# Will this change to a Trainium2 kernel pass its check?

The kernel runs 3 model parts in a row (nemotron, olmoe, olmo) on the 8 cores of one Trainium2 chip. It is written with Tile and Bass and kept as a source tree under src/, which a build step joins into one file. The check builds it, runs it in the instruction-level simulator with the race detector on, and compares the outputs with a reference. The source before the change passes.

## The change

~~~diff
--- a/src/common/arena.py
+++ b/src/common/arena.py
@@ -1,10 +1,12 @@
 from src.common.base import SIZE
+from src.common.stages import ORDER
 KB = 1024
 BANK = 2 * KB
 CONST = (0, 15 * KB)
 SCRATCH = (15 * KB, 8 * KB)
 ACTS = (23 * KB, 36 * KB)
 WEIGHTS = (59 * KB, 148 * KB)
+LENT = (23 * KB + 19200, 32768 - 19200, "MOE_DOWN3")
 def width(shape, dtype):
     n = SIZE[dtype]
     for d in shape[1:]:
@@ -14,7 +16,8 @@
     def __init__(self, tc, sbuf, psum):
         self.tc, self.sbuf, self.psum = tc, sbuf, psum
         self.next_const, self.next_scratch = CONST[0], SCRATCH[0]
-        self.held = [(WEIGHTS[0], WEIGHTS[0] + WEIGHTS[1], -1)]
+        lent, size, stage = LENT
+        self.held = [(lent, lent + size, ORDER[stage]), (WEIGHTS[0], sum(WEIGHTS), -1)]
     def const(self, name, shape, dtype):
         at = self.next_const
         self.next_const += width(shape, dtype)
@@ -31,11 +34,11 @@
     def weight(self, name, shape, dtype, last, done):
         size, best = width(shape, dtype), None
         for i, (start, _, _) in enumerate(self.held):
-            j, free = i, -1
-            while j < len(self.held) and self.held[j][0] < start + size:
-                free = max(free, self.held[j][2])
+            j, end, free = i, start, -1
+            while j < len(self.held) and self.held[j][0] == end < start + size:
+                end, free = self.held[j][1], max(free, self.held[j][2])
                 j += 1
-            if self.held[j - 1][1] >= start + size and (best is None or free < best[0]):
+            if end >= start + size and (best is None or free < best[0]):
                 best = (free, start, i, j)
         free, start, i, j = best
         if free > done:
--- a/src/common/stages.py
+++ b/src/common/stages.py
@@ -3,6 +3,6 @@
 for _e in range(3):
     _NAMES += [f"MOE_GATE{_e + 1}", f"MOE_DOWN{_e}", f"MOE_UP{_e + 1}"]
 _NAMES += ["MOE_DOWN3"]
-_NAMES += ["OLMO_QKV", "OLMO_KEYS", "OLMO_VALUES", "OLMO_O", "OLMO_UP", "OLMO_DOWN"]
+_NAMES += ["OLMO_QKV", *(f"OLMO_{what}{i}" for what in ("KEYS", "VALUES") for i in range(4)), "OLMO_O", "OLMO_UP", "OLMO_DOWN"]
 ORDER = {name: i for i, name in enumerate(_NAMES)}
 
--- a/src/olmo/cache.py
+++ b/src/olmo/cache.py
@@ -7,7 +7,7 @@
 def loads(k, name, last):
     src = k.ins["olmo_" + name].rearrange("b h (s i) e -> (h s) b (i e)", i=BLOCKS)
     for i in range(PIECES):
-        k.stream.add(f"o_{name}{i}", src[:, i * N : (i + 1) * N, :], last)
+        k.stream.add(f"o_{name}{i}", src[:, i * N : (i + 1) * N, :], f"{last}{i}")
 def turn_keys(k, piece):
     nc, t, steps, banks = k.nc, k.stream[f"o_k_past{piece}"], [], [k.arena.bank(f"o_kt{piece}_{n}", [P, 2, BLOCKS * P], BF16, n) for n in range(4)]
     for n, i in enumerate(range(0, N, 2)):
--- a/src/olmo/layer.py
+++ b/src/olmo/layer.py
@@ -4,7 +4,7 @@
 from src.common.matmul import warm
 from src.olmo import attend, cache, final, mlp, oproj, plan, qkv
 from src.olmo.config import B, CHUNKS, HEADS, OWN, ROWS
-BESIDE_ATTENTION = "o_w_up1"
+BESIDE_ATTENTION = "o_w_up0"
 class State:
     pass
 def loads(k):
@@ -38,13 +38,14 @@
     attend.clear(k, s)
     for i in range(cache.PIECES):
         attend.scores(k, s, i)
-    k.stream.fill("OLMO_KEYS", BESIDE_ATTENTION)
+        k.stream.fill(f"OLMO_KEYS{i}", BESIDE_ATTENTION)
     attend.head_norms(k, s)
     attend.turn_scores(k, s)
     attend.softmax(k, s)
     attend.turn_probs(k, s)
     for i in range(cache.PIECES):
         attend.mix(k, s, i)
+        k.stream.fill(f"OLMO_VALUES{i}", BESIDE_ATTENTION)
     attend.send(k, s)
     warm(k, 60, 7)
     oproj.project(k, s)
--- a/src/olmo/plan.py
+++ b/src/olmo/plan.py
@@ -2,6 +2,6 @@
 PROBS, PROBS_BF, PROBS_T, NEW, MIX, PAY, RSTD = 5120, 7168, 8192, 3072, 3456, 3648, 3840
 X2, X2_BF, SILU, HID, SEND = 9216, 12288, 13824, 14592, 15360
 SQUARE2, GAINED, OWN = 16896, 17088, 17472
-MIX_ALL, Y_ALL, RECV, LAST = 23424, 24960, 26624, 28160
-ROWS, OUT = 29696, 19328
+MIX_ALL, Y_ALL, RECV, LAST = 34304, 17664, 5120, 6656
+ROWS, OUT = 13824, 9216
 
~~~

## Review

The arena holds ACTS as a fixed 36 KB window at 23 KB, so the lent bytes are ACTS offsets 19200 to 32768. Which calls of act, weight, fill and add exist in src/?

~~~text
$ grep -rnE '\.act\(|\.weight\(|stream\.|ORDER|\.fill\(|BESIDE' src
src/nemotron/down.py:10:        k.stream.add(f"n_wd{b}", src[:, :, b * 3 * P : (b + 1) * 3 * P], "NEM_DOWN", parts)
src/nemotron/down.py:13:    send, weights = k.arena.act(f"n_send{j}", [P, 8, T], BF16, plan.SEND[j]), {m: k.stream[f"n_wd{m // 3}"] for m in range(j * 8, j * 8 + 8)}
src/nemotron/layer.py:7:BESIDE_ATTENTION, BESIDE_MLP = "n_wd2", "e_w_up01"
src/nemotron/layer.py:47:    k.stream.hold(s.arrived)
src/nemotron/layer.py:48:    k.stream.fill("NEM_O", BESIDE_MLP)
src/nemotron/layer.py:50:    k.stream.fill("NEM_UP", BESIDE_MLP)
src/nemotron/ln.py:7:    s.x = k.arena.act("nx", [TILE, TILES, D], BF16, plan.X)
src/nemotron/ln.py:17:    waste = k.arena.act("n_waste", [TILE, D], BF16, plan.H)
src/nemotron/ln.py:35:        h = k.arena.act(f"nh{step}{part}", [P, b - a, T], BF16, plan.H + (c0 + a) * T * 2)
src/nemotron/up.py:11:        k.stream.add(f"n_wup{j}", src[:, j * 8 : j * 8 + 8, :], "NEM_UP")
src/nemotron/up.py:28:        t = k.arena.act(f"n_shift{b}", [P, 2, T], F32, plan.SHIFT + b * 1536)
src/nemotron/up.py:45:        v, hid = k.arena.act(f"n_v{b}", [P, n, T], F32, plan.UP_TEMP[b % 2]), k.arena.act(f"n_hid{b}", [P, n, T], BF16, plan.HID + b * 768)
src/nemotron/attend.py:6:ORDER = (2, 0, 1)
src/nemotron/attend.py:10:    for h in ORDER:
src/nemotron/attend.py:42:    out = k.arena.act(f"n_mix{h}", [P, T], BF16, plan.MIX[h])
src/nemotron/attend.py:47:    a, b, c = ORDER
src/nemotron/qkv.py:8:    k.stream.add("n_wk", by_row("w_k"), "NEM_QKV")
src/nemotron/qkv.py:9:    k.stream.add("n_wv", by_row("w_v"), "NEM_QKV")
src/nemotron/qkv.py:11:        k.stream.add(f"n_wq{i}", by_row("w_q")[:, i * 6 : i * 6 + 6, :], "NEM_QKV")
src/nemotron/oproj.py:10:        k.stream.add(f"n_wo{j}", src[:, :, j * 8 * P : (j + 1) * 8 * P], "NEM_O")
src/nemotron/oproj.py:28:        send, w = k.arena.act(f"n_sendo{j}", [P, 8, T], BF16, plan.SEND_O[j]), k.stream[f"n_wo{j}"]
src/nemotron/oproj.py:37:        m = k.arena.act(f"n_middle{j}", [P, T], F32, plan.MIDDLE + j * 768)
src/nemotron/oproj.py:55:    s.plain, s.square = (k.arena.act(f"n_{n}", [P, OWN, T], F32, at) for n, at in (("plain", plan.PLAIN), ("square", plan.SQUARE)))
src/schedule.py:29:        k.stream.fill("START", nemotron.BESIDE_ATTENTION)
src/schedule.py:40:        assert k.stream.traced == len(k.stream.queue)
src/common/stages.py:7:ORDER = {name: i for i, name in enumerate(_NAMES)}
src/common/stream.py:3:from src.common.stages import ORDER
src/common/stream.py:11:        self.queue.append((name, src, ORDER[last], parts))
src/common/stream.py:17:            t = self.k.arena.weight(name, list(src.shape), BF16, last, ORDER[done])
src/olmoe/experts.py:11:                k.stream.add(f"e_{n}{e}{i}", rows(n, e)[:, i * 8 : i * 8 + 8, :], f"MOE_{n[2:].upper()}{e}")
src/olmoe/experts.py:14:            k.stream.add(f"e_w_down{e}{b}", rows("w_down", e)[:, :, b * width : (b + 1) * width], f"MOE_DOWN{e}")
src/olmoe/experts.py:25:    g, s.silu = k.arena.act(f"e_g{e}", [P, HID, T], F32, plan.GATE[e % 2]), k.arena.act(f"e_si{e}", [P, HID, T], BF16, plan.SILU[e % 2])
src/olmoe/experts.py:30:    u, hid = k.arena.act(f"e_u{e}", [P, HID, T], F32, plan.UPPED[e % 2]), k.arena.act(f"e_h{e}", [P, HID, T], BF16, plan.HID[e % 2])
src/olmoe/layer.py:34:    k.stream.hold(before.arrived)
src/olmoe/layer.py:35:    k.stream.fill("NEM_DOWN")
src/olmoe/layer.py:43:    k.stream.fill("NEM_DOWN")
src/olmoe/layer.py:45:    k.stream.fill("MOE_QKV")
src/olmoe/layer.py:57:    k.stream.fill("MOE_O")
src/olmoe/layer.py:68:        k.stream.fill(f"MOE_GATE{e}")
src/olmoe/layer.py:73:            k.stream.fill(f"MOE_DOWN{e - 1}")
(67 lines in all)
~~~

The list was cut at 40 of 67 lines and shows some of the MOE stage fills and the expert tiles placed at plan.GATE, UPPED, SILU and HID. Stream use by the OLMO layer is touched by the change. In what order do the stages, fills and tiles of src/olmo/layer.py stand?

~~~text
$ cat -n src/olmo/layer.py | sed -n '1,66p'
1	from src.common.base import BF16, F32, P
2	from src.common.consts import Vectors, rotation, rows
3	from src.common.kernel import EXP_LN, SILU
4	from src.common.matmul import warm
5	from src.olmo import attend, cache, final, mlp, oproj, plan, qkv
6	from src.olmo.config import B, CHUNKS, HEADS, OWN, ROWS
7	BESIDE_ATTENTION = "o_w_up1"
8	class State:
9	    pass
10	def loads(k):
11	    qkv.loads(k)
12	    cache.loads(k, "k_past", "OLMO_KEYS")
13	    cache.loads(k, "v_past", "OLMO_VALUES")
14	    oproj.loads(k)
15	    mlp.loads(k)
16	def start(k):
17	    s = State()
18	    s.vec = Vectors(k, "o", [(n, rows(k.ins["olmo_" + n])) for n in ("g_qn", "g_kn", "g_a2", "g_m2")])
19	    s.angle_rows = qkv.angles(k)
20	    s.every = k.arena.const("o_every", [8, 2 * B], F32)
21	    s.turn = rotation(k, "o_turn", P // 2)
22	    return s
23	def prepare(k, s):
24	    s.vec.make(6)
25	    qkv.angle_columns(k, s)
26	def run(k, s, x, before, finish_before, store_rows):
27	    act, const = k.arena.act, k.arena.const
28	    s.x = x[:].rearrange("p r (j b) -> p j r b", j=OWN)
29	    s.every2 = const("o_every2", [8, B], F32)
30	    s.mix_all, s.y_all = act("o_mixg", [P, 8, HEADS * B], BF16, plan.MIX_ALL), act("o_yall", [P, 8, OWN * B], BF16, plan.Y_ALL)
31	    qkv.project(k, s)
32	    k.exchange.end()
33	    k.exchange.begin([before.out_all, s.mix_all, s.y_all, s.every2], 4)
34	    k.stream.fill("OLMO_QKV", BESIDE_ATTENTION)
35	    finish_before()
36	    before.send(k)
37	    attend.own_scores(k, s)
38	    attend.clear(k, s)
39	    for i in range(cache.PIECES):
40	        attend.scores(k, s, i)
41	    k.stream.fill("OLMO_KEYS", BESIDE_ATTENTION)
42	    attend.head_norms(k, s)
43	    attend.turn_scores(k, s)
44	    attend.softmax(k, s)
45	    attend.turn_probs(k, s)
46	    for i in range(cache.PIECES):
47	        attend.mix(k, s, i)
48	    attend.send(k, s)
49	    warm(k, 60, 7)
50	    oproj.project(k, s)
51	    warm(k, 60, 7)
52	    k.stream.hold(s.arrived)
53	    k.stream.fill("OLMO_O")
54	    store_rows()
55	    oproj.residual(k, s)
56	    k.exchange.end()
57	    s.recv, s.last = act("o_recv", [P, 8, CHUNKS * ROWS], BF16, plan.RECV), act("o_last", [P, 8, CHUNKS * ROWS], BF16, plan.LAST)
58	    k.exchange.begin([s.recv, s.last], 2)
59	    k.tables(SILU)
60	    mlp.hidden(k, s)
61	    k.tables(EXP_LN)
62	    mlp.down(k, s)
63	    warm(k, 20, 1)
64	    final.finish(k, s)
65	    k.exchange.end()
66	    final.output(k, s)
~~~

The MOE act tiles are placed from src/olmoe/plan.py. Which offsets there lie at or above 19200?

~~~text
$ cat -n src/olmoe/plan.py | sed -n '1,12p'
1	SQUARE, GAINED = (3072, 0), (16224, 26624)
2	QK, TURN_TEMP, QR, V = 12288, 13312, 14336, 15360
3	KEY_ROW, SCORES = 15872, (16384, 16896)
4	PROBS, PROBS_BF, PROBS_T, MIX = (17408, 17920), (18432, 18688), (18944, 2048), (2304, 2560)
5	SEND_O, RECV_O, X2_ALL = (26624, 28672), (30720, 32768), (5120, 7168)
6	X2, PAY, X_OWN = 34816, (35840, 36096), 36352
7	RSTD, GATES = 9216, 9728
8	GATE, SILU, UPPED, HID = (12288, 14336), (16384, 17408), (26624, 28672), (30720, 31744)
9	SEND, RECV = (19328, 20864), (0, 1536)
10	Y = (34304, 34496)
11	Y_ALL = 32768
12	OWN_ROWS, OUT = 4096, 4608
~~~

The olmoe plan puts SEND at 19328 and 20864, UPPED at 26624 and 28672 and HID at 30720 and 31744, all inside the lent bytes. What do lines 76 to 95 of the olmoe layer do after the experts?

~~~text
$ cat -n src/olmoe/layer.py | sed -n '76,95p'
76	    k.tables(EXP_LN)
77	    k.exchange.end()
78	    combine.buffers(k, s)
79	    k.exchange.begin([*s.recv, s.y_all, next_sums], 4)
80	    for b in range(4):
81	        experts.down(k, s, EXPERTS - 1, b)
82	        combine.collect(k, s, 0, b)
83	    combine.scatter(k, s, 0)
84	    k.stream.fill(f"MOE_DOWN{EXPERTS - 1}")
85	    for b in range(4):
86	        combine.collect(k, s, 1, b)
87	    combine.scatter(k, s, 1)
88	    turn_keys(0)
89	    turn_keys(1)
90	    combine.fold(k, s, 0)
91	    turn_keys(2)
92	    turn_keys(3)
93	def finish(k, s):
94	    combine.fold(k, s, 1)
95	    combine.rows(k, s)
~~~

The SEND offsets may still be in use when MOE_DOWN3 is done. Which tiles does src/olmoe/combine.py place and which instructions read them?

~~~text
$ cat -n src/olmoe/combine.py | sed -n '1,39p'
1	from src.common.base import ALU, BF16, F32, P
2	from src.common.exchange import GATHER, SCATTER
3	from src.common.matmul import accumulate
4	from src.olmoe import plan
5	from src.olmoe.config import OWN, T
6	NEXT = 48
7	PARTS = ((0, NEXT), (NEXT, T))
8	def collect(k, s, part, bank):
9	    (t0, t1), nc = PARTS[part], k.nc
10	    j, r = bank // 2, bank % 2 * 4
11	    dst = s.send[part][:, r : r + 4, j * (t1 - t0) : (j + 1) * (t1 - t0)]
12	    (nc.scalar.copy if bank % 2 else nc.vector.tensor_copy)(out=dst, in_=s.sums[bank][:, :, t0:t1])
13	def buffers(k, s):
14	    w, act = [OWN * (t1 - t0) for t0, t1 in PARTS], k.arena.act
15	    s.send = [act(f"e_send{n}", [P, 8, w[n]], BF16, plan.SEND[n]) for n in range(2)]
16	    s.recv = [act(f"e_recv{n}", [P, 8, w[n]], BF16, plan.RECV[n]) for n in range(2)]
17	    s.y_all = act("e_yall", [P, 8, w[0]], BF16, plan.Y_ALL)
18	def scatter(k, s, part):
19	    k.exchange.send(s.recv[part][:], s.send[part][:], SCATTER)
20	def fold(k, s, part):
21	    t0, t1 = PARTS[part]
22	    ps, y = k.arena.bank(f"e_fold{part}", [P, OWN, t1 - t0], F32, 4 + part), k.arena.act(f"e_yo{part}", [P, OWN, t1 - t0], BF16, plan.Y[part])
23	    accumulate(k.nc, ps[:].rearrange("p m t -> p (m t)"), [(k.consts.ident[:], s.recv[part][:, r, :]) for r in range(8)])
24	    k.nc.vector.tensor_tensor(out=y[:], in0=ps[:], in1=s.x2[:, :, t0:t1], op=ALU.add)
25	    s.y.append(y)
26	    if part == 0:
27	        s.arrived = k.exchange.send(s.y_all[:], y[:].rearrange("p m t -> p (m t)"), GATHER)
28	def rows(k, s):
29	    nc, act = k.nc, k.arena.act
30	    own, ps = act("e_own16", [P, OWN, T], BF16, plan.OWN_ROWS), k.arena.bank("e_out", [T, OWN, P], BF16, 7)
31	    for y, (t0, t1) in zip(s.y, PARTS):
32	        nc.scalar.copy(out=own[:, :, t0:t1], in_=y[:])
33	    for m in range(OWN):
34	        nc.tensor.transpose(ps[:, m, :], own[:, m, :], k.consts.ident[:])
35	    s.out = act("e_rows", [T, OWN * P], BF16, plan.OUT)
36	    nc.scalar.copy(out=s.out[:], in_=ps[:].rearrange("p m f -> p (m f)"))
37	def send(k, s):
38	    rows = s.out_all[:, :].rearrange("t (j r f) -> r t j f", r=8, j=OWN)
39	    k.exchange.to_first(s.out_all[:, :], lambda r: [(rows[r], s.out[:])])
~~~

combine.collect for part 1 writes s.send[1] at ACTS 20864, inside the lent bytes, and stands after the fill of MOE_DOWN3 in olmoe/layer.py lines 84 to 87. In what order does src/schedule.py call the three layers, the turn hooks and the store of rows?

~~~text
$ cat -n src/schedule.py | sed -n '1,40p'
1	from src.common.kernel import EXP_LN, Kernel
2	from src.nemotron import down
3	from src.nemotron import layer as nemotron
4	from src.nemotron import output
5	from src.olmo import cache
6	from src.olmo import layer as olmo
7	from src.olmoe import combine, qkv
8	from src.olmoe import layer as olmoe
9	class Before:
10	    def __init__(self, state, send):
11	        self.out_all, self.arrived, self._send, self._state = state.out_all, state.arrived, send, state
12	    def send(self, k):
13	        self._send(k, self._state)
14	def store_rows(k, states):
15	    with k.tc.If(k.nc.sync.partition_id() == 0):
16	        for state, out in zip(states, k.outs):
17	            k.nc.sync.dma_start(out=out[:, :], in_=state.out_all[:, :])
18	def run(tc, ins, outs):
19	    with tc.sbuf_pool(name="plan", bufs=1) as sbuf, tc.psum_pool(name="banks", bufs=1) as psum, tc.manual_schedule():
20	        k = Kernel(tc, ins, outs, sbuf, psum)
21	        nemotron.loads(k)
22	        down.loads(k, range(3), parts=2)
23	        down.loads(k, range(3, 5))
24	        qkv.loads(k)
25	        down.loads(k, range(5, 8))
26	        olmoe.loads(k)
27	        olmo.loads(k)
28	        first = nemotron.start(k)
29	        k.stream.fill("START", nemotron.BESIDE_ATTENTION)
30	        k.tables(EXP_LN)
31	        second, third = olmoe.start(k), olmo.start(k)
32	        nemotron.run(k, first, second.every)
33	        olmoe.prepare(k, second)
34	        olmoe.begin(k, second, first.y_all)
35	        first.out_all = k.nc.dram_tensor("n_rows", outs[0].shape, outs[0].dtype)
36	        olmoe.run(k, second, Before(first, output.send), lambda: nemotron.finish(k, first), lambda piece: cache.turn_keys(k, piece), third.every)
37	        olmo.prepare(k, third)
38	        second.out_all = k.nc.dram_tensor("e_rows_all", outs[1].shape, outs[1].dtype)
39	        olmo.run(k, third, second.y_all, Before(second, combine.send), lambda: olmoe.finish(k, second), lambda: store_rows(k, (first, second)))
40	        assert k.stream.traced == len(k.stream.queue)
~~~

The receive tiles are handed to k.exchange.begin, and k.exchange.end follows later. What do those two calls do in src/common/exchange.py?

~~~text
$ cat -n src/common/exchange.py | sed -n '1,33p'
1	from concourse.mybir import EngineType
2	from concourse.replica_groups import get_cc_xor_peer_info
3	from src.common.base import CORES
4	GROUP = [list(range(CORES))]
5	GATHER = "R p c -> S p R c"
6	GATHER_SUMS = "R p c -> S (R p) c"
7	SCATTER = "R p S c -> S p R c"
8	class Exchange:
9	    def __init__(self, k):
10	        self.k, self.tc, self.guard, self.round, self.free = k, k.tc, None, None, []
11	    def begin(self, tiles, sends):
12	        self.guard = self.tc.collective(replica_groups=GROUP, shared_outs=[t[tuple(slice(None) for _ in t.shape)] for t in tiles], sems=sends)
13	        self.round = self.guard.__enter__()
14	        self.free = list(self.round.sems)
15	    def end(self):
16	        self.guard.__exit__(None, None, None)
17	    def send(self, into, source, pattern):
18	        sem = self.free.pop(0)
19	        how = {"rearrange": pattern} if pattern == SCATTER else {"repeat": pattern}
20	        return self.round.wait_inc(sem, self.round.remote_dma_broadcast_einops(into, source, remote_sem=sem, **how), acquire=[into])
21	    def to_first(self, whole, parts):
22	        sem = self.free.pop(0)
23	        for arm in self.tc.SwitchCoreId([EngineType.Pool]):
24	            rank = arm.logical % CORES
25	            peers = [get_cc_xor_peer_info(arm.logical - rank + r, r, node_id_4=int(arm) // 128) for r in range(CORES)]
26	            for into, source in parts(rank):
27	                if rank:
28	                    to = peers[rank]
29	                    self.round.remote_dma(into, source, remote_sem=sem, pid=to.peer_pid, routing_id=to.peer_routing_id, dma_engine_mask=to.peer_dma_mask)
30	                else:
31	                    self.k.nc.gpsimd.dma_start(out=into, in_=source)
32	            if not rank:
33	                self.round.wait_inc(sem, len(parts(0)) * sum(p.peer_dma_mask.bit_count() for p in peers[1:]), acquire=[whole])
~~~

olmo/layer.py line 30 places o_mixg at plan.MIX_ALL. What values of B, HEADS, OWN, CHUNKS and ROWS does the olmo config give?

~~~text
$ cat -n src/olmo/config.py | sed -n '1,14p'
1	from src.common.base import ALL
2	B, D, HIDDEN = 48, 2048, 8192
3	CHUNKS = D // 128
4	HEADS = 2
5	OWN = 2
6	UP = HIDDEN // 8 // 128
7	ROWS = B // 8
8	EPS = 1e-6
9	SCALE = 0.088388348
10	def shards():
11	    cols, rows, vec = (None, ALL), (ALL, None), (ALL,)
12	    names = {"w_q": cols, "w_k": cols, "w_v": cols, "w_o": cols, "g_qn": vec, "g_kn": vec, "g_a2": vec}
13	    names |= {"w_gate": cols, "w_up": cols, "w_down": rows, "k_past": (None, ALL, None, None), "v_past": (None, ALL, None, None)}
14	    return {"olmo_" + n: s for n, s in names.items()}
~~~

With B 48, o_mixg takes 8 x 96 x 2 = 1536 bytes, now 34304 to 35840, over e_yo0 and e_yo1 at 34304 and 34496 and the offset plan.X2 at 34816, while olmo/layer.py line 30 places it before line 35 runs fold of part 1. The placed tile passes to a pool of one buffer, so the library decides what an overlap means. Which lines of the pages treat overlapping tiles, offsets and releases?

~~~text
$ grep -rnE 'overlap|offset=.*tile|manual_schedule|release.*tile|deadlock' docs
(library or docs, not printed)
~~~

The offset plan.X2 must be tied to a tile. Which lines of src/olmoe place and read the tile at plan.X2, plan.Y and the other upper offsets?

~~~text
$ grep -rnE 'plan\.(X2|PAY|X_OWN|Y|GAINED|SEND|UPPED|HID)|s\.x2\b' src/olmoe
src/olmoe/experts.py:30:    u, hid = k.arena.act(f"e_u{e}", [P, HID, T], F32, plan.UPPED[e % 2]), k.arena.act(f"e_h{e}", [P, HID, T], BF16, plan.HID[e % 2])
src/olmoe/layer.py:41:    s.x2_all = [act(f"e_x2g{j}", [P, 8, T], BF16, plan.X2_ALL[j]) for j in range(OWN)]
src/olmoe/combine.py:15:    s.send = [act(f"e_send{n}", [P, 8, w[n]], BF16, plan.SEND[n]) for n in range(2)]
src/olmoe/combine.py:17:    s.y_all = act("e_yall", [P, 8, w[0]], BF16, plan.Y_ALL)
src/olmoe/combine.py:22:    ps, y = k.arena.bank(f"e_fold{part}", [P, OWN, t1 - t0], F32, 4 + part), k.arena.act(f"e_yo{part}", [P, OWN, t1 - t0], BF16, plan.Y[part])
src/olmoe/combine.py:24:    k.nc.vector.tensor_tensor(out=y[:], in0=ps[:], in1=s.x2[:, :, t0:t1], op=ALU.add)
src/olmoe/qkv.py:23:        g = k.arena.act(f"e_xg{c}", [P, T], BF16, plan.GAINED[j] + c % 8 * 256)
src/olmoe/oproj.py:11:    s.x_own = k.arena.act("e_xown", [P, OWN, T], BF16, plan.X_OWN)
src/olmoe/oproj.py:16:        send, steps = k.arena.act(f"e_sendo{j}", [P, 8, T], BF16, plan.SEND_O[j]), []
src/olmoe/oproj.py:26:    s.x2, square = act("e_x2", [P, OWN, T], F32, plan.X2), const("e_x2q", [P, OWN, T], BF16)
src/olmoe/oproj.py:28:        ps, pay, g = bank(f"e_x2ps{j}", [P, T], F32, j), act(f"e_pay{j}", [P, T], BF16, plan.PAY[j]), s.vec["g_m"][:, j : j + 1]
src/olmoe/oproj.py:33:        nc.vector.tensor_copy(out=s.x2[:, j, :], in_=ps[:])
~~~

The pages point to docs/trainium-docs/programming-models/02-tile.md line 48. What does the page say of tiles placed over each other?

~~~text
$ cat -n docs/trainium-docs/programming-models/02-tile.md | sed -n '44,72p'
(library or docs, not printed)
~~~

The page says of tiles placed with offset= that the first write to one waits for the last use of those written before it on the same bytes. What do the pages say of shared_outs?

~~~text
$ grep -rnE shared_outs docs
(library or docs, not printed)
~~~

Line 87 of 02-tile.md counts writes by other cores into a tile among the users that Tile does not see, and asks that the signal which permits such writes name the tile: through its release= (or synchronizes=, for nc.gpsimd.remote_sem_update), or through shared_outs of tc.collective. Does the check report a cycle of waits?

## Verdict

1. The change lends ACTS 19200 to 32768 to weights after MOE_DOWN3 and moves OLMO buffers; MIX_ALL goes from 23424 to 34304.
2. o_mixg takes 8 x 96 x 2 = 1536 bytes, 34304 to 35840. It now covers bytes of e_yo0 (34304), e_yo1 (34496) and e_x2 (34816).
3. olmo/layer.py line 33 lists o_mixg in the exchange before line 35 runs olmoe.finish. There combine.py line 24 reads e_x2 and first writes e_yo1, and rows reads e_yo0 and e_yo1.
4. 02-tile.md lines 48 and 87: the first write of a tile placed by offset waits for the last use of those written before it on the same bytes, and the signal that allows other cores' writes into a tile has to list it. The entry signal likely waits for line 24 (e_x2), while line 24 likely waits for the last use of o_mixg, which needs the exchange: a cycle. This weighs most. How the entry signal is counted was not read through.
5. Second hazard: e_send1 (from 20864) lies in the lent bytes, and its first write follows fill MOE_DOWN3 (olmoe/layer.py lines 84 to 86). A cache piece there would be written first, and its last use in attention stands behind fold of part 1: also a cycle. Which tile lands there was not worked out, so it stays open.
6. Also open: the other moved offsets and the freeing of cache pieces one by one.

Forecast: deadlock.

## The check

~~~text
tile_stack_nemotron_olmoe_olmo.py: 41 modules, 1477 lines
E   concourse.bass_interp.DeadlockException: Deadlock detected!
E   Tile o_kt0_0_4599 (needed by I-7583, InstRemoteWaitInc from src/common/pipeline.py:8) is waiting for a slot of tag 'offset=0 bytes=2048 bufs=1 align_bytes=32' of pool 'banks' (bufs=1); all of that tag's slots are held by e_y0_3580.
E   Tile e_send1_4490 (needed by I-4594, InstTensorCopy from src/olmoe/combine.py:12) is waiting for a slot of tag 'offset=44416 bytes=2560 bufs=1 align_bytes=32' of pool 'plan' (bufs=1); live tiles on the bytes of that tag's free slots: o_v_past3_4578.
E   Tile o_w_gate1_5033 (needed by I-7637, InstRemoteWaitInc from src/common/stream.py:21) is waiting for a slot of tag 'offset=72704 bytes=16384 bufs=1 align_bytes=32' of pool 'plan' (bufs=1); live tiles on the bytes of that tag's free slots: o_w_k_4003, o_w_q_3926.
E   If the tiles on a line above must be live at the same time, raise bufs= for their tag or give some of them another tag.
E   If tiles on the same bytes must be live at the same time, give one of them other bytes, for example with offset= or a larger ring window.
Core 0 deadlocked waiting for tile slot o_kt0_0_4599 (space=PSUM, bytes=262144, tag=Some("offset=0 bytes=2048 bufs=1 align_bytes=32_banks_98")) in I-7583
Core 0 deadlocked waiting for tile slot e_send1_4490 (space=SB, bytes=327680, tag=Some("offset=44416 bytes=2560 bufs=1 align_bytes=32_plan_95")) in I-4594
Core 0 deadlocked waiting for tile slot e_send1_4490 (space=SB, bytes=327680, tag=Some("offset=44416 bytes=2560 bufs=1 align_bytes=32_plan_95")) in I-4593
Core 0 deadlocked waiting for tile slot o_w_gate1_5033 (space=SB, bytes=2097152, tag=Some("offset=72704 bytes=16384 bufs=1 align_bytes=32_plan_95")) in I-7637
(cores stuck: [0]; every core's waits and its program are in check.log)
1 failed
~~~

## Finding the cause

The check answered the open point: o_v_past3 lies on the bytes of e_send1 at 44416, which is 23552 + 20864, and combine.py line 12 waits for it. How does the entry signal use shared_outs, which matters for o_mixg over e_yo1 and e_x2?

~~~text
$ cat -n lib/concourse/tile.py | sed -n '2426,2505p'
(library or docs, not printed)
~~~

The message names e_send1, e_y0 and gate slots, and no line of it names o_mixg. Does check.log hold any other waits for tiles such as o_mixg, e_yo1 or e_x2?

~~~text
$ grep -rnE 'o_mixg|e_yo[01]|waiting for (a )?slot' check.log
11437:E   Tile o_kt0_0_4599 (needed by I-7583, InstRemoteWaitInc from src/common/pipeline.py:8) is waiting for a slot of tag 'offset=0 bytes=2048 bufs=1 align_bytes=32' of pool 'banks' (bufs=1); all of that tag's slots are held by e_y0_3580.
11438:E   Tile e_send1_4490 (needed by I-4594, InstTensorCopy from src/olmoe/combine.py:12) is waiting for a slot of tag 'offset=44416 bytes=2560 bufs=1 align_bytes=32' of pool 'plan' (bufs=1); live tiles on the bytes of that tag's free slots: o_v_past3_4578.
11439:E   Tile o_w_gate1_5033 (needed by I-7637, InstRemoteWaitInc from src/common/stream.py:21) is waiting for a slot of tag 'offset=72704 bytes=16384 bufs=1 align_bytes=32' of pool 'plan' (bufs=1); live tiles on the bytes of that tag's free slots: o_w_k_4003, o_w_q_3926.
~~~

The bytes from 12288 on are a candidate for e_send1, with e_g tiles there until activate of expert 3. Which placements in src/olmoe use the olmoe plan entries near them?

~~~text
$ grep -rnE 'plan\.(GATE|SILU|RSTD|GATES|QK|TURN_TEMP|QR|V|KEY_ROW|OWN_ROWS|OUT|Y_ALL)\b' src/olmoe
src/olmoe/experts.py:25:    g, s.silu = k.arena.act(f"e_g{e}", [P, HID, T], F32, plan.GATE[e % 2]), k.arena.act(f"e_si{e}", [P, HID, T], BF16, plan.SILU[e % 2])
src/olmoe/attend.py:14:    s.key = k.arena.act("e_key", [T, T], F32, plan.KEY_ROW)
src/olmoe/combine.py:17:    s.y_all = act("e_yall", [P, 8, w[0]], BF16, plan.Y_ALL)
src/olmoe/combine.py:30:    own, ps = act("e_own16", [P, OWN, T], BF16, plan.OWN_ROWS), k.arena.bank("e_out", [T, OWN, P], BF16, 7)
src/olmoe/combine.py:35:    s.out = act("e_rows", [T, OWN * P], BF16, plan.OUT)
src/olmoe/qkv.py:34:    squares, s.raw = const("e_qk2", [P, 2 * HEADS, T], BF16), act("e_qkr", [P, 2 * HEADS, T], BF16, plan.QK)
src/olmoe/qkv.py:46:    s.q, temp = act("e_qr", [P, 2 * HEADS, T], BF16, plan.QR), act("e_turn", [P, 2 * HEADS, T], BF16, plan.TURN_TEMP)
src/olmoe/qkv.py:50:    s.rstd, s.v = const("e_rstd", [T, 1], F32), act("e_v16", [T, HEADS * P], BF16, plan.V)
src/olmoe/oproj.py:48:    s.rstd_row, s.gate_rows = act("e_rstdrow", [P, T], F32, plan.RSTD), act("e_gaterows", [P, EXPERTS, T], F32, plan.GATES)
~~~

No line of check.log names o_mixg or e_yo1. Among the tiles placed on the bytes 12288 to 16384 are the e_g tiles, last read by activate of expert 3, at experts.py line 27. Does the kernel pass with both e_send tiles placed there?

The message says that e_send1, at 44416 = 23552 + 20864, waits for bytes on which o_v_past3 is live. LENT in src/common/arena.py hands ACTS 19200 to 32768 to the stream once MOE_DOWN3 is done. olmoe/layer.py line 84 fills at that stage, yet lines 85 to 87 first write e_send1 after it (combine.py line 12) and then send it. o_v_past3 takes the bytes first and is released after attend.mix of piece 3, which stands after collect and scatter of part 1, so both wait for ever. plan.SEND = (19328, 20864) in src/olmoe/plan.py was not moved when the change lent those bytes. The e_g tiles at 12288 to 16384 are last read by activate(3), before the first collect; 1536 + 2560 = 4096 bytes fit there.

~~~diff
--- a/src/olmoe/plan.py
+++ b/src/olmoe/plan.py
@@ -6,7 +6,7 @@
 X2, PAY, X_OWN = 34816, (35840, 36096), 36352
 RSTD, GATES = 9216, 9728
 GATE, SILU, UPPED, HID = (12288, 14336), (16384, 17408), (26624, 28672), (30720, 31744)
-SEND, RECV = (19328, 20864), (0, 1536)
+SEND, RECV = (12288, 13824), (0, 1536)
 Y = (34304, 34496)
 Y_ALL = 32768
 OWN_ROWS, OUT = 4096, 4608
~~~

The build likely gets past e_send1 and the kernel likely passes. The entry signal for o_mixg likely waits for e_x2, e_yo0 and e_yo1, whose last uses need nothing from the Pool queue; if that is wrong, a new deadlock that names o_mixg would appear.

~~~text
tile_stack_nemotron_olmoe_olmo.py: 41 modules, 1477 lines
E   concourse.bass_interp.DeadlockException: Deadlock detected!
E   Tile o_w_up0_5690 (needed by I-7649, InstRemoteWaitInc from src/common/stream.py:21) is waiting for a slot of tag 'offset=175104 bytes=16384 bufs=1 align_bytes=32' of pool 'plan' (bufs=1); live tiles on the bytes of that tag's free slots: o_k_past0_4081.
E   Tile o_mixg_4908 (needed by I-5031, InstRemoteDMABroadcastHostgenTriggerAnt from src/common/exchange.py:13) is waiting for a slot of tag 'offset=57856 bytes=1536 bufs=1 align_bytes=32' of pool 'plan' (bufs=1); live tiles on the bytes of that tag's free slots: e_x2_2399.
E   If tiles on the same bytes must be live at the same time, give one of them other bytes, for example with offset= or a larger ring window.
Core 0 deadlocked waiting for tile slot o_w_up0_5690 (space=SB, bytes=2097152, tag=Some("offset=175104 bytes=16384 bufs=1 align_bytes=32_plan_95")) in I-7649
Core 0 deadlocked waiting for tile slot o_mixg_4908 (space=SB, bytes=196608, tag=Some("offset=57856 bytes=1536 bufs=1 align_bytes=32_plan_95")) in I-5031
(cores stuck: [0]; every core's waits and its program are in check.log)
1 failed
~~~

The e_send1 wait is gone; now o_mixg at 57856, which is 23552 + 34304, waits for the live e_x2 and is needed by I-5031 on the trigger at exchange.py line 13. What do the lines about I-5031 and the stuck instructions of e_x2 and e_yo1 in check.log say?

~~~text
$ grep -rnE 'I-5031\b|e_yo1|mixg' check.log
2:Core 0, ins I-5032, InstRegisterAlu from src/common/exchange.py:13 deadlocked waiting for instruction I-5031, InstRemoteDMABroadcastHostgenTriggerAnt from src/common/exchange.py:13 to start in instruction I-5032
3:Core 0, ins I-5048, InstTensorTensor from src/olmoe/combine.py:24 deadlocked waiting for instruction I-5031, InstRemoteDMABroadcastHostgenTriggerAnt from src/common/exchange.py:13 to start in instruction I-5048
12:Core 0, ins I-5057, BassTileSwitchBlock from src/common/exchange.py:23 deadlocked waiting for instruction I-5031, InstRemoteDMABroadcastHostgenTriggerAnt from src/common/exchange.py:13 to complete in instruction I-5057
334:Core 0, ins I-6110, InstRemoteDMABroadcastHostgenTriggerAnt from src/common/exchange.py:20 deadlocked waiting for instruction I-5031, InstRemoteDMABroadcastHostgenTriggerAnt from src/common/exchange.py:13 to complete in instruction I-6110
851:Core 0, ins I-6111, InstRemoteWaitInc from src/common/exchange.py:20 deadlocked waiting for instruction I-5031, InstRemoteDMABroadcastHostgenTriggerAnt from src/common/exchange.py:13 to start in instruction I-6111
1097:Core 0, ins I-6211, InstRemoteDMABroadcastHostgenTriggerAnt from src/common/exchange.py:20 deadlocked waiting for instruction I-5031, InstRemoteDMABroadcastHostgenTriggerAnt from src/common/exchange.py:13 to complete in instruction I-6211
1101:Core 0, ins I-6212, InstRemoteWaitInc from src/common/exchange.py:20 deadlocked waiting for instruction I-5031, InstRemoteDMABroadcastHostgenTriggerAnt from src/common/exchange.py:13 to start in instruction I-6212
1111:Core 0, ins I-6218, InstRemoteDMABroadcastHostgenTriggerAnt from src/common/exchange.py:20 deadlocked waiting for instruction I-5031, InstRemoteDMABroadcastHostgenTriggerAnt from src/common/exchange.py:13 to complete in instruction I-6218
1115:Core 0, ins I-6219, InstRemoteWaitInc from src/common/exchange.py:20 deadlocked waiting for instruction I-5031, InstRemoteDMABroadcastHostgenTriggerAnt from src/common/exchange.py:13 to start in instruction I-6219
1305:Core 0, ins I-6298, BassTileConditionalBlock from src/schedule.py:15 deadlocked waiting for instruction I-5031, InstRemoteDMABroadcastHostgenTriggerAnt from src/common/exchange.py:13 to complete in instruction I-6298
1498:Core 0, ins I-6321, InstRemoteDMABroadcastHostgenTriggerAnt from src/common/exchange.py:13 deadlocked waiting for instruction I-5031, InstRemoteDMABroadcastHostgenTriggerAnt from src/common/exchange.py:13 to start in instruction I-6321
3074:Core 0, ins I-6833, BassTilePoolBoundary (release boundary of pool plan) from src/schedule.py:19 deadlocked waiting for instruction I-5031, InstRemoteDMABroadcastHostgenTriggerAnt from src/common/exchange.py:13 to complete in instruction I-6833
4721:Core 0 deadlocked waiting for tile slot o_mixg_4908 (space=SB, bytes=196608, tag=Some("offset=57856 bytes=1536 bufs=1 align_bytes=32_plan_95")) in instruction I-5031
[cut]
~~~

A new place for o_mixg must be free from exchange.begin until its last use, possibly until the exchange ends at olmo/layer.py line 56. Which tiles does src/olmo/oproj.py write before that end?

~~~text
$ cat -n src/olmo/oproj.py | sed -n '9,38p'
9	def project(k, s):
10	    nc, act, bank, const = k.nc, k.arena.act, k.arena.bank, k.arena.scratch
11	    ps = bank("o_o", [P, OWN, B], F32, 0)
12	    for m in range(OWN):
13	        accumulate(nc, ps[:, m, :], [(k.stream["o_wo"][:, c, m * P : (m + 1) * P], s.mix_all[:, c // HEADS, c % HEADS * B : (c % HEADS + 1) * B]) for c in range(CHUNKS)])
14	    pay, square = act("o_pay", [P, OWN, B], BF16, plan.PAY), const("o_y2", [P, OWN, B], BF16)
15	    nc.scalar.activation(out=square[:], in_=ps[:], func=ACT.Square)
16	    for m in range(OWN):
17	        nc.vector.tensor_scalar(out=pay[:, m, :], in0=ps[:, m, :], scalar1=s.vec["g_a2"][:, m : m + 1], scalar2=None, op0=ALU.mult)
18	    k.exchange.send(s.y_all[:], pay[:].rearrange("p m b -> p (m b)"), GATHER)
19	    sums, own = bank("o_sums2", [1, B], F32, 1), const("o_own2", [1, B], F32)
20	    row_sums(k, sums[:], [square[:, m, :] for m in range(OWN)])
21	    nc.vector.tensor_copy(out=own[:], in_=sums[:])
22	    s.arrived = k.exchange.send(s.every2[:], own[:], GATHER_SUMS)
23	def residual(k, s):
24	    nc, act, const = k.nc, k.arena.act, k.arena.scratch
25	    total, ps = const("o_total2", [B, 1], F32), k.arena.bank("o_rstd", [P, B], F32, 2)
26	    over_cores(k, total, s.every2, k.arena.bank("o_totps", [B, 1], F32, 3))
27	    rsqrt(k, total[:], total[:], 1.0 / D, EPS)
28	    spread(k, ps[:], total[:], B)
29	    rstd = act("o_rstdrow", [P, B], F32, plan.RSTD)
30	    nc.vector.tensor_copy(out=rstd[:], in_=ps[:])
31	    s.x2, s.x2_bf = act("o_x2", [P, CHUNKS, B], F32, plan.X2), act("o_x2b", [P, CHUNKS, B], BF16, plan.X2_BF)
32	    y, wide = s.y_all[:].rearrange("p r (m b) -> p (r m) b", m=OWN), rstd[:, None, :].to_broadcast([P, 8, B])
33	    halves = [(slice(j * 8, j * 8 + 8), s.x[:, j, :, :]) for j in range(2)]
34	    for rows, x in halves:
35	        nc.vector.tensor_tensor(out=s.x2[:, rows, :], in0=y[:, rows, :], in1=wide, op=ALU.mult)
36	        nc.vector.tensor_tensor(out=s.x2_bf[:, rows, :], in0=s.x2[:, rows, :], in1=x, op=ALU.add)
37	    for rows, x in halves:
38	        nc.vector.tensor_tensor(out=s.x2[:, rows, :], in0=s.x2[:, rows, :], in1=x, op=ALU.add)
~~~

The wait is reported from the Tile scheduler, and the reader of e_x2 in fold of part 1 must be among what is held. Which instructions of src/olmoe/combine.py and src/common/exchange.py does check.log list?

~~~text
$ grep -rnE 'combine\.py:(23|24|27|32)|exchange\.py:1[0-9]' check.log
2:Core 0, ins I-5032, InstRegisterAlu from src/common/exchange.py:13 deadlocked waiting for instruction I-5031, InstRemoteDMABroadcastHostgenTriggerAnt from src/common/exchange.py:13 to start in instruction I-5032
3:Core 0, ins I-5048, InstTensorTensor from src/olmoe/combine.py:24 deadlocked waiting for instruction I-5031, InstRemoteDMABroadcastHostgenTriggerAnt from src/common/exchange.py:13 to start in instruction I-5048
4:Core 0, ins I-5052, InstTensorCopy from src/olmoe/combine.py:32 deadlocked waiting for instruction I-5048, InstTensorTensor from src/olmoe/combine.py:24 to complete in instruction I-5052
5:Core 0, ins I-5053, InstMatmult from src/olmoe/combine.py:34 deadlocked waiting for instruction I-5052, InstTensorCopy from src/olmoe/combine.py:32 to complete in instruction I-5053
6:Core 0, ins I-5054, InstMatmult from src/olmoe/combine.py:34 deadlocked waiting for instruction I-5052, InstTensorCopy from src/olmoe/combine.py:32 to complete in instruction I-5054
10:Core 0, ins I-5056, InstTensorCopy from src/olmoe/combine.py:36 deadlocked waiting for instruction I-5052, InstTensorCopy from src/olmoe/combine.py:32 to start in instruction I-5056
12:Core 0, ins I-5057, BassTileSwitchBlock from src/common/exchange.py:23 deadlocked waiting for instruction I-5031, InstRemoteDMABroadcastHostgenTriggerAnt from src/common/exchange.py:13 to complete in instruction I-5057
13:Core 0, ins I-5057, BassTileSwitchBlock from src/common/exchange.py:23 deadlocked waiting for instruction I-5032, InstRegisterAlu from src/common/exchange.py:13 to start in instruction I-5057
14:Core 0, ins I-5636, InstTensorTensor from src/olmo/attend.py:10 deadlocked waiting for instruction I-5048, InstTensorTensor from src/olmoe/combine.py:24 to start in instruction I-5636
334:Core 0, ins I-6110, InstRemoteDMABroadcastHostgenTriggerAnt from src/common/exchange.py:20 deadlocked waiting for instruction I-5031, InstRemoteDMABroadcastHostgenTriggerAnt from src/common/exchange.py:13 to complete in instruction I-6110
405:Core 0, ins I-6110, InstRemoteDMABroadcastHostgenTriggerAnt from src/common/exchange.py:20 deadlocked waiting for instruction I-5032, InstRegisterAlu from src/common/exchange.py:13 to start in instruction I-6110
851:Core 0, ins I-6111, InstRemoteWaitInc from src/common/exchange.py:20 deadlocked waiting for instruction I-5031, InstRemoteDMABroadcastHostgenTriggerAnt from src/common/exchange.py:13 to start in instruction I-6111
1097:Core 0, ins I-6211, InstRemoteDMABroadcastHostgenTriggerAnt from src/common/exchange.py:20 deadlocked waiting for instruction I-5031, InstRemoteDMABroadcastHostgenTriggerAnt from src/common/exchange.py:13 to complete in instruction I-6211
1101:Core 0, ins I-6212, InstRemoteWaitInc from src/common/exchange.py:20 deadlocked waiting for instruction I-5031, InstRemoteDMABroadcastHostgenTriggerAnt from src/common/exchange.py:13 to start in instruction I-6212
[cut]
~~~

check.log answers that combine.py line 24 (I-5048) waits for I-5031 to start, while I-5031 waits for the bytes of e_x2. olmo/oproj.py read o_mixg at line 13 and writes from 9216 to 13824 in residual. Does the kernel pass with o_mixg at 13824 to 15360, bytes that the OLMO tiles of hidden reuse after the exchange ends?

The message says that o_mixg, at 57856 = 23552 + 34304, needed by the entry signal I-5031, waits while e_x2 is live on its bytes. plan.MIX_ALL = 34304 in src/olmo/plan.py sets o_mixg, 1536 bytes, over e_yo0, e_yo1 and e_x2 (34816). olmo/layer.py line 33 starts the exchange before line 35 runs fold of part 1. That fold, combine.py line 24 (I-5048), reads e_x2 and, per check.log, waits for I-5031 to start, while I-5031 waits for e_x2 to be released, so both wait for ever. o_w_up0 likely waits for o_k_past0 as a result, since the attention behind never runs. The change set this off by moving MIX_ALL from 23424. Among the earlier tiles on the bytes from 13824 on are e_g2, e_g3 and e_send1, whose uses were written before the exchange begins.

~~~diff
--- a/src/olmo/plan.py
+++ b/src/olmo/plan.py
@@ -2,6 +2,6 @@
 PROBS, PROBS_BF, PROBS_T, NEW, MIX, PAY, RSTD = 5120, 7168, 8192, 3072, 3456, 3648, 3840
 X2, X2_BF, SILU, HID, SEND = 9216, 12288, 13824, 14592, 15360
 SQUARE2, GAINED, OWN = 16896, 17088, 17472
-MIX_ALL, Y_ALL, RECV, LAST = 34304, 17664, 5120, 6656
+MIX_ALL, Y_ALL, RECV, LAST = 13824, 17664, 5120, 6656
 ROWS, OUT = 13824, 9216
 
~~~

The kernel likely passes. o_mixg ends at 15360, below o_yall at 17664, and the OLMO tiles of hidden at 13824 and 14592, plan.SILU and plan.HID, are first written in mlp.hidden, after exchange.end. The main doubt is another moved offset not yet reached.

~~~text
tile_stack_nemotron_olmoe_olmo.py: 41 modules, 1477 lines
Relative error of output 0 in the simulator: 5.372e-03
Relative error of output 1 in the simulator: 6.168e-03
Relative error of output 2 in the simulator: 7.955e-03
1 passed
~~~

The fix was run again with one part left out at a time (lines of the changed kernel):
- src/olmo/plan.py:5: needed; without it: E   concourse.bass_interp.DeadlockException: Deadlock detected!
- src/olmoe/plan.py:9: needed; without it: E   concourse.bass_interp.DeadlockException: Deadlock detected!

## Why

LENT in src/common/arena.py let o_v_past3 take bytes of e_send1, and the first run left src/olmoe/combine.py line 12 waiting for it, while attend.mix of piece 3 stands later still. MIX_ALL = 34304 set o_mixg over e_x2: in the next run the entry signal I-5031 waited for those bytes, and I-5048, the reader at combine.py line 24, for I-5031 to start. Why I-5048 waits so was not isolated. The last run passed; leaving out either move brought a deadlock back.

The first try slipped in expecting the last use of e_x2 to need nothing from the Pool queue; check.log shows I-5048 waiting for the entry signal.

In these runs the build deadlocked with o_v_past3 over e_send1 or o_mixg over e_x2, uses of the covered tile still to come, and passed with neither overlap.

Read before the verdict: src/olmo/layer.py:1-66, src/olmoe/plan.py:1-12, src/olmoe/layer.py:76-95, src/olmoe/combine.py:1-39, src/schedule.py:1-40, src/common/exchange.py:1-33, src/olmo/config.py:1-14, docs/trainium-docs/programming-models/02-tile.md:44-72.
